# Will this change to a Trainium2 kernel pass its check?

The kernel runs 3 model parts in a row (glmedge, zamba, falcon3) on the 8 cores of one Trainium2 chip. It is written with Tile and Bass and kept as a source tree under src/, which a build step joins into one file. The check builds it, runs it in the instruction-level simulator with the race detector on, and compares the outputs with a reference. The source before the change passes.

## The change

~~~diff
--- a/src/common/sems.py
+++ b/src/common/sems.py
@@ -8,7 +8,7 @@
     oproj_pe oproj_dve oproj_act ss_pe ss_dve
     ffn_pe ffn_dve ffn_act down_pe down_dve down_act add_pe x2_dve x2_act
     zc_dve zc_act zp_pe zu_dve zn_dve dt_pe dt_dve dt_act run_pe run_dve run_tp run_act
-    cv_pe cv_act cv_dve lk_pe lk_act vd_pe vd_dve z_pe z_dve z_act
+    cv_pe cv_act cv_dve lk_pe lk_act vd_pe vd_dve z_pe zs_dve z_dve z_act
     fd_pe fd_act fd_dve mx_pe gt_dve gt_act zo_pe zo_dve zo_act za_pe x3_dve
     kt_pe kt_dve kt_act fx_dve fx_act fx_pool fx_pe x3_here fin_here
     out_pe out_act y_sent yo_done sent told
--- a/src/common/vectors.py
+++ b/src/common/vectors.py
@@ -14,7 +14,7 @@
         k.sp.dma_start(out=tile[:], in_=k.ins["glmedge_" + name].rearrange("(b p) i -> p b i", p=128)).then_inc(k.s.angles, 16)
 def load(k):
     t, ins = k.t, k.ins
-    put = lambda out, source: k.pool.dma_start(out=out, in_=source).then_inc(k.s.small, 16)
+    put = lambda out, source: k.sp.dma_start(out=out, in_=source).then_inc(k.s.small, 16)
     put(t.xown[:], ins["glmedge_x"].rearrange("(b p) d -> p b d", p=128)[:, :, bass.ds(k.pid * 256, 256)])
     for row, n, name in ((GM, 2, "glmedge_g_m"), (ZA, 2, "zamba_g_a"), (GO, 4, "zamba_g_o"), (FA, 2, "falcon3_g_a")):
         put(t.rows[row:row + n, :], ins[name].rearrange("(m p) -> m p", p=128))
--- a/src/falcon3/final.py
+++ b/src/falcon3/final.py
@@ -10,7 +10,7 @@
     a, b = (t.fsum[:, i, :].rearrange("p (h n i) -> p n h i", h=2, n=16) for i in range(2))
     k.dve.tensor_tensor(out=t.fy[:], in0=a, in1=b, op=OP.add).then_inc(s.fx_dve, 1)
     k.pe.wait_ge(s.fx_dve, 25)
-    k.pe.wait_ge(s.z_dve, 6)
+    k.pe.wait_ge(s.z_dve, 3)
     k.pe.wait_ge(s.fd_act, 12)
     for j, bank in enumerate(BANKS):
         ps = k.bank[bank].bitcast(BF16)
--- a/src/falcon3/loads.py
+++ b/src/falcon3/loads.py
@@ -1,4 +1,4 @@
-from src.common import exchange, stream
+from src.common import stream
 from src.falcon3 import plan
 def _cache(k, slots, name, free):
     out = []
@@ -8,7 +8,6 @@
         out.append((slot, free[i], [(to[:, a:a + 4, :], of[:, a:a + 4, :]) for a in (0, 4)]))
     return out
 def keys(k):
-    k.sp.wait_ge(k.s.recv[exchange.X2][2], 16)
     return _cache(k, plan.K, "k_past", (None, (k.s.down_pe, 12)))
 def loads(k):
     s, w = k.s, lambda name: k.ins["falcon3_" + name].rearrange("(k p) c -> p k c", p=128)
--- a/src/glmedge/down.py
+++ b/src/glmedge/down.py
@@ -1,15 +1,19 @@
 from src.common import exchange, norm, outputs, partial, stream, vectors
 from src.common.types import AF, OP
-from src.glmedge import plan
+from src.glmedge import ffn, plan
 def project(k, b, span):
     t, s = k.t, k.s
     if (b, span[0]) == (0, 0):
         for i in range(3):
             k.pe.wait_ge(s.full[plan.WD[i]], plan.FULL_WD[i])
-        k.pe.wait_ge(s.ffn_dve, 21)
+        k.pe.wait_ge(s.att_pt, 3)
+        k.pe.wait_ge(s.att_mix, 3)
+        k.pe.wait_ge(s.ss_dve, 2)
+    if span[0] == 0:
+        k.pe.wait_ge(s.ffn_dve, ffn.READY[b])
     weights = lambda j: stream.view(k, plan.WD[j // 2], 2, 2048)[:, j % 2, :]
     features = [t.hid[:, j, b * 128:(b + 1) * 128] for j in range(6)]
-    partial.groups(k, b, b, span, (0, 1, 2, 3), weights, features, (s.down_pe, s.down_act, s.down_dve))
+    partial.groups(k, b, b, span, (0, 1, 2), weights, features, (s.down_pe, s.down_act, s.down_dve))
     if span[-1] == 3:
         k.pool.wait_ge(s.down_act, 2 * b + 2)
         k.pool.wait_ge(s.down_dve, 2 * b + 2)
@@ -17,7 +21,7 @@
 def add(k, b):
     t, s, cols, ps = k.t, k.s, slice(b * 128, (b + 1) * 128), k.bank[6 + b % 2]
     k.pe.wait_ge(s.recv[exchange.PART][b], 16)
-    k.pe.wait_ge(s.ffn_dve, 17)
+    k.pe.wait_ge(s.ffn_dve, 17 if b else 14)
     if b == 2:
         k.pe.wait_ge(s.ss_dve, 4)
     partial.add(k, exchange.PART, b, ps[:, 0:256]).then_inc(s.add_pe, 1)
--- a/src/glmedge/ffn.py
+++ b/src/glmedge/ffn.py
@@ -1,12 +1,9 @@
 from src.common import exchange, matmul, norm, stream
 from src.common.types import AF, OP
 from src.glmedge import plan
-BLOCK_BANKS = (4, 6, 7)
-BANKS = {2: (0, 1), 3: (2, 3), 4: (4, 6), 5: (0, 1)}
-def _x(k, c, b):
-    return exchange.place(k, exchange.X1, b)[:, c // 2, c % 2 * 128:c % 2 * 128 + 128]
-def _weights(k, up, j):
-    return stream.area(k, plan.WGU[j // 3], 3, 2, 16, 384)[:, up, :, j % 3 * 128:j % 3 * 128 + 128]
+STEPS = ((0, 0), (1, 0), (0, 1), (1, 1), (2, 0), (2, 1))
+READY = (9, 12, 18)
+BANKS = ((4, 6), (7, 3))
 def statistics(k, b):
     k.act.preload_act_table_set(norm.TABLE)
     k.act.wait_ge(k.s.recv[exchange.X1][b], 16)
@@ -14,54 +11,35 @@
 def spread(k, b):
     k.pe.wait_ge(k.s.own_act, 2)
     norm.spread(k, 3 + b, 5, 3 * b + 9)
-def project_block(k, b):
-    s = k.s
-    if b == 0:
+def project(k, f):
+    s, (b, half) = k.s, STEPS[f]
+    if f in (0, 2):
         for up in range(2):
-            k.pe.wait_ge(s.full[plan.WGU[0] + up], 32)
+            k.pe.wait_ge(s.full[plan.WGU[half] + up], 32)
+    if f == 0:
         k.pe.wait_ge(s.att_act, 6)
-    k.pe.wait_ge(s.recv[exchange.X1][b], 16)
-    for up in range(2):
-        for j in range(2):
-            w = _weights(k, up, j)
-            pairs = [(w[:, c, :], _x(k, c, b)) for c in range(16)]
-            last = matmul.run(k, k.bank[BLOCK_BANKS[b]][:, (2 * up + j) * 128:(2 * up + j + 1) * 128], pairs)
-    last.then_inc(s.ffn_pe, 1)
-def project(k, j):
-    s = k.s
-    if j == 2:
-        k.pe.wait_ge(s.att_mix, 3)
-    elif j == 3:
+    elif f == 1:
         k.pe.wait_ge(s.ss_dve, 3)
     else:
-        k.pe.wait_ge(s.ffn_dve, {4: 5, 5: 11}[j])
+        k.pe.wait_ge(s.ffn_dve, 3 * f - 4)
+    k.pe.wait_ge(s.recv[exchange.X1][b], 16)
+    x, w = exchange.place(k, exchange.X1, b), stream.area(k, plan.WGU[half], 3, 2, 16, 384)
     for up in range(2):
-        if j == 3:
-            k.pe.wait_ge(s.full[plan.WGU[1] + up], 32)
-        w, ps = _weights(k, up, j), k.bank[BANKS[j][up]]
-        for b in range(3):
-            last = matmul.run(k, ps[:, b * 128:(b + 1) * 128], [(w[:, c, :], _x(k, c, b)) for c in range(16)])
+        for j in range(3):
+            pairs = [(w[:, up, c, j * 128:(j + 1) * 128], x[:, c // 2, c % 2 * 128:c % 2 * 128 + 128]) for c in range(16)]
+            last = matmul.run(k, k.bank[BANKS[f % 2][up]][:, j * 128:(j + 1) * 128], pairs)
         last.then_inc(s.ffn_pe, 1)
-def _finish(k, step, silu, gs, us, out):
-    k.act.wait_ge(k.s.ffn_dve, 3 * step + 1)
-    k.act.activation(silu, gs, AF.Silu).then_inc(k.s.ffn_act, 1)
-    k.dve.wait_ge(k.s.ffn_act, step + 1)
-    k.dve.wait_ge(k.s.ffn_dve, 3 * step + 2)
-    k.dve.tensor_tensor(out=out, in0=silu, in1=us, op=OP.mult).then_inc(k.s.ffn_dve, 1)
-def activate_block(k, b):
-    t, s, i, ps = k.t, k.s, b % 2, k.bank[BLOCK_BANKS[b]]
-    pair = lambda a: a.rearrange("p (j t) -> p j t", j=2)
-    bc = t.bc[:, 3 + b, :].unsqueeze(1).to_broadcast([128, 2, 128])
+def activate(k, f):
+    t, s, i, (b, half) = k.t, k.s, f % 2, STEPS[f]
+    three = lambda a: a.rearrange("p (j t) -> p j t", j=3)
+    bc = t.bc[:, 3 + b, :].unsqueeze(1).to_broadcast([128, 3, 128])
     k.dve.wait_ge(s.bc_act, 4 + b)
-    k.dve.wait_ge(s.ffn_pe, b + 1)
     for up, to in ((0, t.gs), (1, t.us)):
-        k.dve.tensor_tensor(out=pair(to[:, i, 0:256]), in0=pair(ps[:, up * 256:up * 256 + 256]), in1=bc, op=OP.mult).then_inc(s.ffn_dve, 1)
-    _finish(k, b, pair(t.silu[:, i, 0:256]), pair(t.gs[:, i, 0:256]), pair(t.us[:, i, 0:256]), t.hid[:, 0:2, b * 128:(b + 1) * 128])
-def activate(k, j):
-    t, s, i, step = k.t, k.s, (j + 1) % 2, j + 1
-    rows = t.bc[:, 3:6, :].rearrange("p b t -> p (b t)")
-    for up, to in ((0, t.gs), (1, t.us)):
-        k.dve.wait_ge(s.ffn_pe, 2 * j + up)
-        k.dve.tensor_tensor(out=to[:, i], in0=k.bank[BANKS[j][up]][:, 0:384], in1=rows, op=OP.mult).then_inc(s.ffn_dve, 1)
-    _finish(k, step, t.silu[:, i], t.gs[:, i], t.us[:, i], t.hid[:, j, :])
+        k.dve.wait_ge(s.ffn_pe, 2 * f + up + 1)
+        k.dve.tensor_tensor(out=three(to[:, i]), in0=three(k.bank[BANKS[i][up]][:, 0:384]), in1=bc, op=OP.mult).then_inc(s.ffn_dve, 1)
+    k.act.wait_ge(s.ffn_dve, 3 * f + 1)
+    k.act.activation(t.silu[:, i], t.gs[:, i], AF.Silu).then_inc(s.ffn_act, 1)
+    k.dve.wait_ge(s.ffn_act, f + 1)
+    k.dve.wait_ge(s.ffn_dve, 3 * f + 2)
+    k.dve.tensor_tensor(out=t.hid[:, 3 * half:3 * half + 3, b * 128:(b + 1) * 128], in0=three(t.silu[:, i]), in1=three(t.us[:, i]), op=OP.mult).then_inc(s.ffn_dve, 1)
 
--- a/src/glmedge/qkv.py
+++ b/src/glmedge/qkv.py
@@ -1,22 +1,23 @@
 from src.common import consts, matmul, stream
 from src.common.types import AF, OP
 from src.glmedge import plan
-def project(k, b, part):
+def project(k, b, i):
     t, s, ps = k.t, k.s, k.bank[2 + b % 2]
     kv, q = stream.view(k, plan.WKV, 2, 16, 128), stream.view(k, plan.WQ, 16, 256)
-    x = t.xg[:, :, b * 128:(b + 1) * 128]
-    if part == 0:
+    x, out = t.xg[:, :, b * 128:(b + 1) * 128], ps[:, i * 128:(i + 1) * 128]
+    if i == 0:
         if b == 0:
             k.pe.wait_ge(s.full[plan.WKV], 32)
-            k.pe.wait_ge(s.full[plan.WQ], 32)
         elif b == 2:
             k.pe.wait_ge(s.v_act, 1)
         k.pe.wait_ge(s.prep_dve, 4 * b + 4)
-        for i, w in enumerate((kv[:, 0], q[:, :, 0:128])):
-            matmul.run(k, ps[:, i * 128:(i + 1) * 128], [(w[:, c, :], x[:, c, :]) for c in range(16)])
+    elif (i, b) == (1, 0):
+        k.pe.wait_ge(s.full[plan.WQ], 32)
+    if i < 3:
+        w = kv[:, 0] if i == 0 else q[:, :, i * 128 - 128:i * 128]
+        matmul.run(k, out, [(w[:, c, :], x[:, c, :]) for c in range(16)])
         return
-    matmul.run(k, ps[:, 256:384], [(q[:, c, 128:256], x[:, c, :]) for c in range(16)])
-    matmul.run(k, ps[:, 384:512], [(x[:, c, :], kv[:, 1, c, :]) for c in range(16)]).then_inc(s.qkv_pe, 1)
+    matmul.run(k, out, [(x[:, c, :], kv[:, 1, c, :]) for c in range(16)]).then_inc(s.qkv_pe, 1)
     k.act.wait_ge(s.qkv_pe, b + 1)
     if b == 2:
         k.act.wait_ge(s.qkv_dve, 3)
--- a/src/schedule.py
+++ b/src/schedule.py
@@ -15,9 +15,10 @@
     for b in range(3):
         prep.fetch(k, b)
     vectors.angles(k)
-    for layer_loads in (loads.first, loads.early, vectors.steps, loads.late, zloads.early, floads.keys, floads.loads, floads.last):
+    stream.emit(k, loads.first(k))
+    vectors.load(k)
+    for layer_loads in (loads.early, vectors.steps, loads.late, zloads.early, zloads.last, floads.keys, floads.loads, floads.last):
         stream.emit(k, layer_loads(k))
-    vectors.load(k)
     k.act.preload_act_table_set(norm.TABLE)
     consts.emit(k)
     prep.gain(k)
@@ -31,30 +32,34 @@
     norm.spread(k, 0, 5, 6, 3)
     prep.scale_tables(k)
     prep.warm(k, 40)
-    qkv.project(k, 0, 0)
-    qkv.project(k, 0, 1)
+    for i in range(4):
+        qkv.project(k, 0, i)
     qkv.values(k, 0)
     qkv.project(k, 1, 0)
     qkv.rotate(k, 0)
     qkv.project(k, 1, 1)
-    qkv.values(k, 1)
+    qkv.project(k, 1, 2)
     attention.scores(k, 0)
     attention.exponents(k, 0)
     attention.divide(k, 0)
-    prep.own(k)
+    qkv.project(k, 1, 3)
+    qkv.values(k, 1)
     qkv.project(k, 2, 0)
     qkv.rotate(k, 1)
     attention.transpose(k, 0)
     qkv.project(k, 2, 1)
+    attention.mix(k, 0)
+    qkv.project(k, 2, 2)
     attention.scores(k, 1)
-    attention.mix(k, 0)
     attention.exponents(k, 1)
+    attention.divide(k, 1)
+    qkv.project(k, 2, 3)
+    qkv.values(k, 2)
+    attention.transpose(k, 1)
     qkv.rotate(k, 2)
-    qkv.values(k, 2)
-    attention.divide(k, 1)
+    attention.mix(k, 1)
+    prep.own(k)
     attention.scores(k, 2)
-    attention.transpose(k, 1)
-    attention.mix(k, 1)
     attention.exponents(k, 2)
     attention.divide(k, 2)
     oproj.project(k, 0)
@@ -62,56 +67,65 @@
     attention.mix(k, 2)
     oproj.residual(k, 0)
     oproj.project(k, 1)
+    oproj.hand_over(k, 0)
     oproj.residual(k, 1)
-    oproj.hand_over(k, 0)
     oproj.project(k, 2)
+    oproj.hand_over(k, 1)
     oproj.residual(k, 2)
-    oproj.hand_over(k, 1)
+    ffn.statistics(k, 0)
+    ffn.project(k, 0)
     oproj.hand_over(k, 2)
     oproj.tell(k)
-    ffn.statistics(k, 0)
-    ffn.project_block(k, 0)
     ffn.spread(k, 0)
-    ffn.activate_block(k, 0)
+    ffn.activate(k, 0)
     for b in (1, 2):
         ffn.statistics(k, b)
-        ffn.project_block(k, b)
+        ffn.project(k, b)
         ffn.spread(k, b)
-        ffn.activate_block(k, b)
-    for j in range(2, 6):
-        ffn.project(k, j)
-        ffn.activate(k, j)
+        ffn.activate(k, b)
+    ffn.project(k, 3)
+    ffn.activate(k, 3)
+    down.project(k, 0, FRONT + REAR)
+    ffn.project(k, 4)
+    ffn.activate(k, 4)
+    down.project(k, 1, FRONT)
+    down.add(k, 0)
+    down.project(k, 1, REAR)
+    ffn.project(k, 5)
+    down.hand_over(k, 0)
+    ffn.activate(k, 5)
     zprep.emit(k)
-    down.project(k, 0, FRONT + REAR)
-    down.project(k, 1, FRONT + REAR)
-    down.add(k, 0)
     down.project(k, 2, FRONT)
-    down.hand_over(k, 0)
+    down.add(k, 1)
     down.project(k, 2, REAR)
-    down.add(k, 1)
+    down.hand_over(k, 1)
 def zamba_front(k):
     project.statistics(k, 0)
-    project.project(k, 0, 0)
-    down.hand_over(k, 1)
-    project.project(k, 0, 1)
+    for part in range(2):
+        project.project(k, 0, part)
     dt.project(k, 0)
+    project.spread(k, 0)
+    project.scale(k, 0)
+    project.gate(k, 0, 0)
     down.add(k, 2)
     down.tell(k)
-    project.spread(k, 0)
-    project.scale(k, 0)
-    project.statistics(k, 1)
-    project.project(k, 1, 0)
+    project.gate(k, 0, 1)
     down.hand_over(k, 2)
     for b in range(2):
         down.store(k, b)
-    project.project(k, 1, 1)
+    project.statistics(k, 1)
+    for part in range(2):
+        project.project(k, 1, part)
     dt.project(k, 1)
     project.spread(k, 1)
     project.scale(k, 1)
     zprep.factors(k)
+    project.gate_scale(k, 0)
+    for part in range(2):
+        project.gate(k, 1, part)
     project.statistics(k, 2)
-    project.project(k, 2, 0)
-    project.project(k, 2, 1)
+    for part in range(2):
+        project.project(k, 2, part)
     dt.project(k, 2)
     dt.softplus(k)
     project.spread(k, 2)
@@ -124,8 +138,6 @@
     for i in range(4, 6):
         conv.convolve(k, i)
     link.products(k)
-    for part in range(2):
-        project.gate(k, 0, part)
     for r in range(3):
         link.values(k, r)
 def zamba_back(k):
@@ -134,7 +146,7 @@
         scan.fade(k, 0, g, 0)
         turn(g)
     project.gate_silu(k, 0)
-    project.gate(k, 1, 0)
+    project.gate_scale(k, 1)
     scan.mix(k, 0, 0)
     scan.mix(k, 0, 1)
     gate.emit(k, 0)
@@ -151,13 +163,13 @@
     turn(5, 6)
     scan.fade(k, 1, 1, 1)
     turn(7, 8)
-    project.gate(k, 1, 1)
+    project.gate(k, 2, 0)
     project.gate_silu(k, 1)
     scan.mix(k, 1, 0)
     scan.mix(k, 1, 1)
     gate.emit(k, 1)
-    for part in range(2):
-        project.gate(k, 2, part)
+    project.gate(k, 2, 1)
+    project.gate_scale(k, 2)
     project.gate_silu(k, 2)
     zoproj.add(k, 0)
     turn(9, 10)
--- a/src/zamba/dt.py
+++ b/src/zamba/dt.py
@@ -3,7 +3,7 @@
 def project(k, b):
     s = k.s
     if b == 0:
-        k.pe.wait_ge(s.ffn_dve, 16)
+        k.pe.wait_ge(s.ffn_dve, 17)
         k.pe.wait_ge(s.steps, 16)
     x = exchange.place(k, exchange.X2, b)
     pairs = [(x[:, c // 2, c % 2 * 128:c % 2 * 128 + 128], k.t.wdt[:, c, :]) for c in range(16)]
--- a/src/zamba/gate.py
+++ b/src/zamba/gate.py
@@ -12,7 +12,7 @@
     k.dve.wait_ge(s.gt_dve, 4 * b + 1)
     k.dve.tensor_tensor(out=t.ga[:], in0=k.bank[4][:], in1=t.skipv[:], op=OP.add).then_inc(s.gt_dve, 1)
     k.dve.wait_ge(s.gt_dve, 4 * b + 2)
-    k.dve.wait_ge(s.z_dve, 2 * b + 2)
+    k.dve.wait_ge(s.z_dve, b + 1)
     k.dve.wait_ge(s.gt_act, b)
     k.dve.tensor_tensor(out=t.gg[:], in0=t.ga[:], in1=t.sz[:, b % 2, :], op=OP.mult).then_inc(s.gt_dve, 1)
     k.dve.wait_ge(s.gt_dve, 4 * b + 3)
--- a/src/zamba/loads.py
+++ b/src/zamba/loads.py
@@ -1,5 +1,5 @@
 import concourse.bass as bass
-from src.common import stream
+from src.common import exchange, stream
 from src.zamba import plan
 def _halves(k, slots, of, free):
     out = []
@@ -12,11 +12,14 @@
     u, pair = k.ins["zamba_w_u"].rearrange("(k p) c -> p k c", p=128), k.pid // 2
     to = stream.view(k, plan.PG, 16, 128)
     out = [(plan.PG, (s.oproj_pe, 3), [(to[:, :, 64 * i:64 * i + 64], u[:, :, bass.ds(pair * 64 + c, 64)]) for i, c in enumerate((4096, 4352))])]
-    out += _halves(k, plan.V, u[:, :, bass.ds(k.pid * 512, 512)], ((s.qkv_pe, 3), (s.ffn_pe, 5)))
+    out += _halves(k, plan.V, u[:, :, bass.ds(k.pid * 512, 512)], ((s.qkv_pe, 3), (s.ffn_pe, 10)))
     out += _halves(k, plan.Z, k.ins["zamba_w_z"].rearrange("(k p) c -> p k c", p=128), (None, None))
-    of = k.ins["zamba_w_o"].rearrange("(j p) c -> p j c", p=128)
+    return out
+def last(k):
+    k.sp.wait_ge(k.s.recv[exchange.X2][2], 16)
+    of, out = k.ins["zamba_w_o"].rearrange("(j p) c -> p j c", p=128), []
     for i, slot in enumerate(plan.O):
         to = stream.view(k, slot, 2, 2048)
-        out.append((slot, (s.ffn_pe, 11), [(to[:, j], of[:, 2 * i + j]) for j in range(2)]))
+        out.append((slot, None, [(to[:, j], of[:, 2 * i + j]) for j in range(2)]))
     return out
 
--- a/src/zamba/plan.py
+++ b/src/zamba/plan.py
@@ -1,6 +1,7 @@
 from src.common.types import BF16, F32
 PLAN = [
-    ("diag", "scratch", 0, [128, 5, 4, 128], BF16), ("zs", "scratch", 0, [128, 512], F32), ("sz", "scratch", 2048, [128, 2, 512], BF16),
+    ("diag", "scratch", 0, [128, 5, 4, 128], BF16), ("sz", "scratch", 2048, [128, 2, 512], BF16),
+    ("zs", "gather", 20576, [128, 2, 512], BF16),
     ("skipv", "scratch", 4096, [128, 512], BF16),
     ("u", "scratch", 5120, [128, 5, 388], BF16), ("pz", "scratch", 5120, [128, 4, 512], BF16),
     ("uT", "scratch", 9216, [128, 4, 384], BF16), ("pg", "scratch", 12288, [64, 2, 384], BF16), ("link", "scratch", 13824, [128, 3, 384], BF16),
--- a/src/zamba/prep.py
+++ b/src/zamba/prep.py
@@ -4,7 +4,7 @@
 def emit(k):
     t, s = k.t, k.s
     made = lambda i: i.then_inc(s.zc_dve, 1)
-    k.dve.wait_ge(s.ffn_dve, 21)
+    k.dve.wait_ge(s.ffn_dve, 18)
     k.dve.wait_ge(s.own_act, 2)
     for b in range(5):
         for j in range(4):
--- a/src/zamba/project.py
+++ b/src/zamba/project.py
@@ -43,25 +43,30 @@
         if b == 0:
             for i in range(2):
                 k.pe.wait_ge(s.full[plan.Z[i]], plan.FULL_Z[i])
-            k.pe.wait_ge(s.cv_dve, 3)
-        else:
-            k.pe.wait_ge(s.z_dve, 2 * b - 1)
+        k.pe.wait_ge(s.x2_dve, 4)
+        k.pe.wait_ge(s.ss_dve, 5)
+        k.pe.wait_ge(s.zs_dve, b)
     for j in (2 * part, 2 * part + 1):
-        last = matmul.run(k, k.bank[0][:, j * 128:(j + 1) * 128], [(_weights(k, plan.Z, c, slice(j * 128, j * 128 + 128)), _x(k, c, b)) for c in range(16)])
+        last = matmul.run(k, k.bank[7][:, j * 128:(j + 1) * 128], [(_weights(k, plan.Z, c, slice(j * 128, j * 128 + 128)), _x(k, c, b)) for c in range(16)])
     if part:
         last.then_inc(s.z_pe, 1)
+def gate_scale(k, b):
+    t, s = k.t, k.s
+    k.dve.wait_ge(s.z_pe, b + 1)
+    k.dve.wait_ge(s.x2_dve, 9)
+    if b == 2:
+        k.dve.wait_ge(s.z_dve, 1)
+    k.dve.tensor_tensor(out=t.zs[:, b % 2, :].rearrange("p (j t) -> p j t", j=4), in0=k.bank[7].rearrange("p (j t) -> p j t", j=4),
+                        in1=t.bc[:, b, :].unsqueeze(1).to_broadcast([128, 4, 128]), op=OP.mult).then_inc(s.zs_dve, 1)
 def gate_silu(k, b):
     t, s = k.t, k.s
-    k.dve.wait_ge(s.z_pe, b + 1)
-    k.dve.wait_ge(s.z_dve, 2 * b)
+    k.act.wait_ge(s.zs_dve, b + 1)
+    k.act.wait_ge(s.cv_dve, 6)
+    k.act.wait_ge(s.z_dve, b)
+    k.act.activation(t.th[:], t.zs[:, b % 2, :], AF.Tanh, scale=0.5).then_inc(s.z_act, 1)
+    k.dve.wait_ge(s.z_act, b + 1)
     k.dve.wait_ge(s.cv_pe, 6)
-    k.dve.tensor_tensor(out=t.zs[:].rearrange("p (j t) -> p j t", j=4), in0=k.bank[0][:].rearrange("p (j t) -> p j t", j=4),
-                        in1=t.bc[:, b, :].unsqueeze(1).to_broadcast([128, 4, 128]), op=OP.mult).then_inc(s.z_dve, 1)
-    k.act.wait_ge(s.z_dve, 2 * b + 1)
-    k.act.wait_ge(s.cv_dve, 6)
-    k.act.activation(t.th[:], t.zs[:], AF.Tanh, scale=0.5).then_inc(s.z_act, 1)
-    k.dve.wait_ge(s.z_act, b + 1)
     if b == 2:
         k.dve.wait_ge(s.gt_dve, 3)
-    k.dve.scalar_tensor_tensor(out=t.sz[:, b % 2, :], in0=t.th[:], scalar=1.0, in1=t.zs[:], op0=OP.add, op1=OP.mult).then_inc(s.z_dve, 1)
+    k.dve.scalar_tensor_tensor(out=t.sz[:, b % 2, :], in0=t.th[:], scalar=1.0, in1=t.zs[:, b % 2, :], op0=OP.add, op1=OP.mult).then_inc(s.z_dve, 1)
 
~~~

## Review

The change moves gate projection to bank 7, places zs in the gather area, reorders loads and drops waits. Which order does src/schedule.py hold before the change from the feed-forward blocks on, and which statements of zamba_front and zamba_back stay?

~~~text
$ cat -n src/schedule.py | sed -n '80,159p'
80	        ffn.activate_block(k, b)
81	    for j in range(2, 6):
82	        ffn.project(k, j)
83	        ffn.activate(k, j)
84	    zprep.emit(k)
85	    down.project(k, 0, FRONT + REAR)
86	    down.project(k, 1, FRONT + REAR)
87	    down.add(k, 0)
88	    down.project(k, 2, FRONT)
89	    down.hand_over(k, 0)
90	    down.project(k, 2, REAR)
91	    down.add(k, 1)
92	def zamba_front(k):
93	    project.statistics(k, 0)
94	    project.project(k, 0, 0)
95	    down.hand_over(k, 1)
96	    project.project(k, 0, 1)
97	    dt.project(k, 0)
98	    down.add(k, 2)
99	    down.tell(k)
100	    project.spread(k, 0)
101	    project.scale(k, 0)
102	    project.statistics(k, 1)
103	    project.project(k, 1, 0)
104	    down.hand_over(k, 2)
105	    for b in range(2):
106	        down.store(k, b)
107	    project.project(k, 1, 1)
108	    dt.project(k, 1)
109	    project.spread(k, 1)
110	    project.scale(k, 1)
111	    zprep.factors(k)
112	    project.statistics(k, 2)
113	    project.project(k, 2, 0)
114	    project.project(k, 2, 1)
115	    dt.project(k, 2)
116	    dt.softplus(k)
117	    project.spread(k, 2)
118	    project.scale(k, 2)
119	    down.store(k, 2)
120	    dt.run(k)
121	    for i in range(4):
122	        conv.convolve(k, i)
123	    dt.turn(k)
124	    for i in range(4, 6):
125	        conv.convolve(k, i)
126	    link.products(k)
127	    for part in range(2):
128	        project.gate(k, 0, part)
129	    for r in range(3):
130	        link.values(k, r)
131	def zamba_back(k):
132	    turn = lambda *which: [keys.turn(k, i) for i in which]
133	    for g in range(2):
134	        scan.fade(k, 0, g, 0)
135	        turn(g)
136	    project.gate_silu(k, 0)
137	    project.gate(k, 1, 0)
138	    scan.mix(k, 0, 0)
139	    scan.mix(k, 0, 1)
140	    gate.emit(k, 0)
141	    scan.fade(k, 1, 0, 0)
142	    turn(2)
143	    scan.fade(k, 1, 0, 1)
144	    turn(3, 4)
145	    zoproj.project(k, 0, FRONT)
146	    gate.sums(k, 0)
147	    zoproj.project(k, 0, REAR)
148	    for b in range(3):
149	        outputs.arrived(k, 0, b)
150	    scan.fade(k, 1, 1, 0)
151	    turn(5, 6)
152	    scan.fade(k, 1, 1, 1)
153	    turn(7, 8)
154	    project.gate(k, 1, 1)
155	    project.gate_silu(k, 1)
156	    scan.mix(k, 1, 0)
157	    scan.mix(k, 1, 1)
158	    gate.emit(k, 1)
159	    for part in range(2):
~~~

zs moves from scratch to gather. Which lines of src/ place tiles in scratch, gather or other areas, with which offsets and shapes?

~~~text
$ grep -rnE '"(scratch|gather|[a-z_0-9]+)", "[a-z]+", [0-9]+, \[|AREAS|gather|scratch' src
src/common/norm.py:4:    ("ss", "state", 13824, [128, 12], F32), ("rs", "state", 13888, [128, 12], F32), ("eight", "state", 13952, [128, 8], F32),
src/common/norm.py:5:    ("bc", "state", 9216, [128, 6, 128], F32),
src/common/norm.py:7:def gathered(k, n, parts, width, eps):
src/common/outputs.py:2:PLAN = [("nat", "state", 12288, [128, 3, 256], BF16)]
src/common/arena.py:16:    "const": (CONST, STATE), "state": (STATE, MESSAGE), "message": (MESSAGE, GATHER), "gather": (GATHER, WEIGHTS),
src/common/arena.py:17:    "weights": (WEIGHTS, KEYS), "keys": (KEYS, SCRATCH), "scratch": (SCRATCH, END),
src/common/stream.py:5:    ("weights", "weights", 0, [128, LATE, SLOT_BYTES // 2], BF16),
src/common/stream.py:6:    ("late", "gather", exchange.SPARE, [128, SLOT_BYTES // 2], BF16),
src/common/consts.py:3:    ("ident", "const", 0, [128, 128], BF16), ("identf", "const", 256, [128, 128], F32), ("tri", "const", 768, [128, 128], F32),
src/common/consts.py:4:    ("onesf", "const", 1280, [128, 128], F32), ("ones", "const", 1792, [128, 128], BF16), ("mask", "const", 2048, [128, 128], BF16),
src/common/consts.py:5:    ("maskT", "const", 2304, [128, 128], BF16), ("perm", "const", 2560, [128, 128], BF16), ("pick", "const", 2816, [128, 8, 128], BF16),
src/common/consts.py:6:    ("eps6", "const", 6112, [128, 1], F32), ("eps5", "const", 6144, [128, 1], F32),
src/common/util.py:4:from concourse.kernels.custom_comms.mesh import tile_mesh_allgather_device, tile_mesh_alltoall_device
src/common/util.py:43:    def gather(self, every, mine):
src/common/util.py:45:        tile_mesh_allgather_device(self.tc, every, mine, "R p c -> S p R c", replica_groups=GROUPS)
src/common/util.py:77:        self.gather(every[:], mine[:].rearrange("p b c -> p (b c)"))
src/common/vectors.py:4:    ("rows", "const", 4864, [32, 128], BF16), ("vec", "const", 5120, [128, 32], F32), ("heads", "const", 5248, [128, 3, 8], BF16),
src/common/vectors.py:5:    ("gain", "const", 5312, [128, 16], BF16), ("gainf", "const", 5344, [128, 16], F32), ("wdt", "const", 5408, [128, 16, 8], BF16),
src/common/vectors.py:6:    ("cosn", "const", 5664, [128, 3, 32], BF16), ("sinn", "const", 5856, [128, 3, 32], BF16), ("xown", "state", 12288, [128, 3, 256], BF16),
src/common/exchange.py:10:    ("g_mix", "gather", 0, [128, 3, 8, 256], BF16), ("g_x2", "gather", 0, [128, 3, 8, 258], BF16),
src/common/exchange.py:11:    ("g_x1", "gather", 12384, [128, 3, 8, 258], BF16), ("g_part", "gather", 24768, [128, 3, 8, 258], BF16),
src/common/exchange.py:12:    ("m_mix", "message", 0, [128, 3, 256], BF16), ("m_x1", "message", 1536, [128, 3, 258], BF16),
src/common/exchange.py:13:    ("m_x2", "message", 3104, [128, 3, 258], BF16), ("m_part", "message", 4672, [128, 2, 8, 258], BF16),
src/zamba/layer.py:53:        env.gather(xA[:], msg[:])
src/zamba/layer.py:136:        env.gather(gA[:], msg2[:])
src/zamba/project.py:28:    norm.gathered(k, 6 + b, exchange.sums(k, exchange.X2, b), 2048, k.t.eps5)
src/zamba/plan.py:3:    ("diag", "scratch", 0, [128, 5, 4, 128], BF16), ("zs", "scratch", 0, [128, 512], F32), ("sz", "scratch", 2048, [128, 2, 512], BF16),
src/zamba/plan.py:4:    ("skipv", "scratch", 4096, [128, 512], BF16),
src/zamba/plan.py:5:    ("u", "scratch", 5120, [128, 5, 388], BF16), ("pz", "scratch", 5120, [128, 4, 512], BF16),
src/zamba/plan.py:6:    ("uT", "scratch", 9216, [128, 4, 384], BF16), ("pg", "scratch", 12288, [64, 2, 384], BF16), ("link", "scratch", 13824, [128, 3, 384], BF16),
src/zamba/plan.py:7:    ("vd", "scratch", 16128, [128, 3, 512], BF16), ("ez", "scratch", 19200, [128, 2, 512], BF16),
src/zamba/plan.py:8:    ("ga", "state", 0, [128, 512], BF16), ("gg", "state", 1024, [128, 512], BF16), ("gq", "state", 2048, [128, 4, 128], BF16),
src/zamba/plan.py:9:    ("zy", "state", 3072, [128, 2, 128], F32), ("nrun", "state", 4096, [128, 384], BF16), ("th", "state", 4864, [128, 512], BF16),
src/zamba/plan.py:10:    ("dx", "state", 5888, [128, 3, 8], F32), ("dl", "state", 5984, [128, 3, 8], F32), ("dt", "state", 6080, [128, 3, 8], F32),
src/zamba/plan.py:11:    ("dh", "state", 6176, [128, 3, 8], F32), ("da", "state", 6272, [128, 3, 8], F32), ("dr", "state", 6368, [128, 3, 8], F32),
src/zamba/plan.py:12:    ("split", "state", 6464, [128, 2, 3, 24], BF16), ("ea", "state", 6752, [128, 8], F32), ("skip", "state", 6784, [128, 4], BF16),
src/zamba/plan.py:13:    ("go", "state", 6816, [128, 4], BF16), ("run", "state", 6848, [128, 384], BF16),
src/zamba/plan.py:14:    ("mg", "message", 0, [128, 2, 4, 128], BF16),
src/zamba/plan.py:15:    ("x3", "message", 12928, [128, 2, 384], BF16),
src/zamba/oproj.py:25:    norm.gathered(k, 9 + b, exchange.sums(k, exchange.ZPART, b), 4096, t.eps5)
(58 lines in all)
~~~

Which lines of src/ name PSUM banks, directly or through constants?

~~~text
$ grep -rnE 'bank\[|BANK|k\.bank' src
src/common/norm.py:18:    t, s, ps = k.t, k.s, k.bank[bank][:, first:first + 128 * count]
src/common/partial.py:7:        ps, before = k.bank[banks[i % len(banks)]], i - len(banks)
src/zamba/link.py:5:    places = [k.bank[6][:, 0:384], k.bank[7][:, 0:256], k.bank[7][:, 256:384]]
src/zamba/link.py:12:    t, s, half = k.t, k.s, k.bank[1 + r][:].bitcast(BF16)
src/zamba/project.py:21:        matmul.run(k, k.bank[b % 2][:, j * 128:(j + 1) * 128], [(_weights(k, plan.V, c, slice(j * 128, j * 128 + 128)), _x(k, c, b)) for c in range(16)])
src/zamba/project.py:24:        matmul.run(k, k.bank[2 + b % 2][:, 0:128], [(w[:, c, :], _x(k, c, b)) for c in range(16)]).then_inc(s.zp_pe, 1)
src/zamba/project.py:38:    k.dve.tensor_tensor(out=t.u[:, 0:4, cols], in0=k.bank[b % 2][:].rearrange("p (j t) -> p j t", j=4), in1=t.bc[:, b, :].unsqueeze(1).to_broadcast([128, 4, 128]), op=OP.mult).then_inc(s.zu_dve, 1)
src/zamba/project.py:39:    k.dve.tensor_tensor(out=t.u[:, 4, cols], in0=k.bank[2 + b % 2][:, 0:128], in1=t.bc[:, b, :], op=OP.mult).then_inc(s.zu_dve, 1)
src/zamba/project.py:50:        last = matmul.run(k, k.bank[0][:, j * 128:(j + 1) * 128], [(_weights(k, plan.Z, c, slice(j * 128, j * 128 + 128)), _x(k, c, b)) for c in range(16)])
src/zamba/project.py:58:    k.dve.tensor_tensor(out=t.zs[:].rearrange("p (j t) -> p j t", j=4), in0=k.bank[0][:].rearrange("p (j t) -> p j t", j=4),
src/zamba/dt.py:10:    matmul.run(k, k.bank[4][:, 8 * b:8 * b + 8], pairs).then_inc(s.dt_pe, 1)
src/zamba/dt.py:16:        k.dve.scalar_tensor_tensor(out=t.dx[:, b, :], in0=k.bank[4][:, 8 * b:8 * b + 8], scalar=t.rs[:, 6 + b:7 + b], in1=t.heads[:, 0, :], op0=OP.mult, op1=OP.add).then_inc(s.dt_dve, 1)
src/zamba/dt.py:30:    t, s, ps = k.t, k.s, k.bank[4]
src/zamba/dt.py:48:    t, s, half = k.t, k.s, k.bank[4][:].bitcast(BF16)
src/zamba/gate.py:13:    k.dve.tensor_tensor(out=t.ga[:], in0=k.bank[4][:], in1=t.skipv[:], op=OP.add).then_inc(s.gt_dve, 1)
src/zamba/gate.py:28:    s, ps = k.s, k.bank[5][:, 384 + b:385 + b]
src/zamba/conv.py:8:        ps = k.bank[6 + i][0:64, 0:384]
src/zamba/conv.py:11:        ps = k.bank[i - 2][:, 0:384]
src/zamba/scan.py:10:    ps, cols, row = k.bank[2 + q % 2], slice(b * 128, b * 128 + 128), slice(r * 128, r * 128 + 128)
src/zamba/scan.py:45:        out = k.bank[4][64 * (h % 2):64 * (h % 2) + 64, h // 2 * 128:h // 2 * 128 + 128]
src/zamba/oproj.py:22:    t, s, cols, ps = k.t, k.s, slice(b * 128, (b + 1) * 128), k.bank[5]
src/zamba/oproj.py:39:    outputs.turn(k, 1, b, k.t.x3, k.bank[5][:])
src/glmedge/down.py:18:    t, s, cols, ps = k.t, k.s, slice(b * 128, (b + 1) * 128), k.bank[6 + b % 2]
src/glmedge/down.py:33:    s, ps = k.s, k.bank[6 + b % 2]
src/glmedge/down.py:46:    outputs.turn(k, 0, b, k.t.x2, k.bank[5][:])
src/glmedge/attention.py:11:        ps, u = k.bank[6 + h], 2 * b + h
src/glmedge/attention.py:24:        k.act.activation(t.p[:, u, :n], k.bank[6 + u % 2][:, :n], AF.Exp, bias=t.stat[:, 1, u:u + 1], scale=plan.SCALE, accum_out=t.stat[:, 2, u:u + 1]).then_inc(s.att_act, 1)
src/glmedge/attention.py:33:    t, s, half = k.t, k.s, k.bank[0][:].bitcast(BF16)
src/glmedge/attention.py:44:    t, s, ps = k.t, k.s, k.bank[1]
src/glmedge/ffn.py:4:BLOCK_BANKS = (4, 6, 7)
src/glmedge/ffn.py:5:BANKS = {2: (0, 1), 3: (2, 3), 4: (4, 6), 5: (0, 1)}
src/glmedge/ffn.py:28:            last = matmul.run(k, k.bank[BLOCK_BANKS[b]][:, (2 * up + j) * 128:(2 * up + j + 1) * 128], pairs)
src/glmedge/ffn.py:41:        w, ps = _weights(k, up, j), k.bank[BANKS[j][up]]
src/glmedge/ffn.py:52:    t, s, i, ps = k.t, k.s, b % 2, k.bank[BLOCK_BANKS[b]]
src/glmedge/ffn.py:65:        k.dve.tensor_tensor(out=to[:, i], in0=k.bank[BANKS[j][up]][:, 0:384], in1=rows, op=OP.mult).then_inc(s.ffn_dve, 1)
src/glmedge/qkv.py:5:    t, s, ps = k.t, k.s, k.bank[2 + b % 2]
src/glmedge/qkv.py:25:    t, s, ps = k.t, k.s, k.bank[4]
src/glmedge/qkv.py:43:    k.act.activation(k.t.v[:, b, :], k.bank[2 + b % 2][:, 384:512], AF.Copy, scale=k.t.rs[:, b:b + 1]).then_inc(k.s.v_act, 1)
src/glmedge/prep.py:24:        n, half = 4 * b + g, k.bank[g % 2][:].bitcast(BF16)
src/glmedge/prep.py:48:        k.pe.matmul(k.bank[7][:, 0:128], k.t.ones[:], k.t.ones[:], start=True, stop=True)
(55 lines in all)
~~~

Placement and bank lists were printed: src/glmedge/down.py adds in banks 6 and 7, src/zamba/link.py writes bank 7 and src/zamba/conv.py writes bank 6 + i. Hazards: bank 7 holding gate block 1, zs bytes, bank 3, ffn_dve counts, small loads. Which i of convolve uses bank 6 + i?

~~~text
$ cat -n src/zamba/conv.py | sed -n '1,23p'
1	from src.common.types import AF, OP
2	def convolve(k, i):
3	    t, s = k.t, k.s
4	    k.pe.wait_ge(s.zu_dve, 6)
5	    k.pe.wait_ge(s.ss_dve, 6)
6	    if i < 2:
7	        q = slice(64 * i, 64 * i + 64)
8	        ps = k.bank[6 + i][0:64, 0:384]
9	        steps = [(t.diag[q, 4, j, q], t.u[q, 4, 1 + j:385 + j]) for j in range(4)]
10	    else:
11	        ps = k.bank[i - 2][:, 0:384]
12	        steps = [(t.diag[:, i - 2, j, :], t.u[:, i - 2, 1 + j:385 + j]) for j in range(4)]
13	    for j, (lhsT, rhs) in enumerate(steps):
14	        last = k.pe.matmul(ps, lhsT, rhs, start=j == 0, stop=j == 3)
15	    last.then_inc(s.cv_pe, 1)
16	    th = t.th[0:ps.shape[0], 0:384]
17	    k.act.wait_ge(s.cv_pe, i + 1)
18	    k.act.wait_ge(s.cv_dve, i)
19	    k.act.activation(th, ps, AF.Tanh, scale=0.5).then_inc(s.cv_act, 1)
20	    k.dve.wait_ge(s.cv_act, i + 1)
21	    k.dve.wait_ge(s.ss_pe, 6)
22	    out = t.pg[:, i, :] if i < 2 else t.uT[:, i - 2, :]
23	    k.dve.scalar_tensor_tensor(out=out, in0=th, scalar=1.0, in1=ps, op0=OP.add, op1=OP.mult).then_inc(s.cv_dve, 1)
~~~

src/zamba/link.py names bank 7 as two places. What does products write there, and what does it wait for first?

~~~text
$ cat -n src/zamba/link.py | sed -n '1,20p'
1	from src.common.types import AF, BF16, OP
2	def products(k):
3	    t, s = k.t, k.s
4	    k.pe.wait_ge(s.cv_dve, 2)
5	    places = [k.bank[6][:, 0:384], k.bank[7][:, 0:256], k.bank[7][:, 256:384]]
6	    for r in range(3):
7	        k.pe.matmul(places[r], t.pg[:, 0, r * 128:(r + 1) * 128], t.pg[:, 1, r * 128:], start=True, stop=True).then_inc(s.lk_pe, 1)
8	    for r in range(3):
9	        k.act.wait_ge(s.lk_pe, (1, 3, 3)[r])
10	        k.act.activation(t.link[:, r, r * 128:], places[r], AF.Copy, scale=0.25).then_inc(s.lk_act, 1)
11	def values(k, r):
12	    t, s, half = k.t, k.s, k.bank[1 + r][:].bitcast(BF16)
13	    k.pe.wait_ge(s.cv_dve, 6)
14	    for b in range(4):
15	        last = k.pe.transpose(half[:, b * 128:(b + 1) * 128], t.uT[:, b, r * 128:(r + 1) * 128], t.ident[:])
16	    last.then_inc(s.vd_pe, 1)
17	    k.dve.wait_ge(s.vd_pe, r + 1)
18	    k.dve.wait_ge(s.dt_dve, 6)
19	    k.dve.tensor_tensor(out=t.vd[:, r, :].rearrange("p (h e) -> p h e", e=64), in0=half[:, 0:512].rearrange("p (h e) -> p h e", e=64),
20	                        in1=t.dh[:, r, :].unsqueeze(2).to_broadcast([128, 8, 64]), op=OP.mult).then_inc(s.vd_dve, 1)
~~~

Bank 7 receives gate block 1 in the new front, then convolve(1) and link products, while gate_scale(1) stands in zamba_back. src/zamba/project.py holds the old gate on bank 0. What do statistics, project, spread, scale and gate wait for on each engine?

~~~text
$ cat -n src/zamba/project.py | sed -n '1,66p'
1	from src.common import exchange, matmul, norm, stream
2	from src.common.types import AF, OP
3	from src.zamba import plan
4	def _weights(k, slots, c, cols):
5	    return stream.view(k, slots[c // 8], 8, 512)[:, c % 8, cols]
6	def _x(k, c, b):
7	    return exchange.place(k, exchange.X2, b)[:, c // 2, c % 2 * 128:c % 2 * 128 + 128]
8	def project(k, b, part):
9	    s = k.s
10	    if part == 0:
11	        if b == 0:
12	            k.pe.wait_ge(s.full[plan.PG], plan.FULL_PG)
13	            for i in range(2):
14	                k.pe.wait_ge(s.full[plan.V[i]], plan.FULL_V[i])
15	            k.pe.wait_ge(s.down_act, 6)
16	            k.pe.wait_ge(s.down_dve, 6)
17	        elif b == 2:
18	            k.pe.wait_ge(s.zu_dve, 2)
19	        k.pe.wait_ge(s.recv[exchange.X2][b], 16)
20	    for j in (2 * part, 2 * part + 1):
21	        matmul.run(k, k.bank[b % 2][:, j * 128:(j + 1) * 128], [(_weights(k, plan.V, c, slice(j * 128, j * 128 + 128)), _x(k, c, b)) for c in range(16)])
22	    if part:
23	        w = stream.view(k, plan.PG, 16, 128)
24	        matmul.run(k, k.bank[2 + b % 2][:, 0:128], [(w[:, c, :], _x(k, c, b)) for c in range(16)]).then_inc(s.zp_pe, 1)
25	def statistics(k, b):
26	    k.act.preload_act_table_set(norm.TABLE)
27	    k.act.wait_ge(k.s.recv[exchange.X2][b], 16)
28	    norm.gathered(k, 6 + b, exchange.sums(k, exchange.X2, b), 2048, k.t.eps5)
29	def spread(k, b):
30	    if b > 0:
31	        k.pe.wait_ge(k.s.out_act, 2)
32	    norm.spread(k, 6 + b, 5, 18 + 3 * b)
33	def scale(k, b):
34	    t, s, cols = k.t, k.s, slice(4 + b * 128, 132 + b * 128)
35	    k.dve.wait_ge(s.zc_dve, 21)
36	    k.dve.wait_ge(s.bc_act, 7 + b)
37	    k.dve.wait_ge(s.zp_pe, b + 1)
38	    k.dve.tensor_tensor(out=t.u[:, 0:4, cols], in0=k.bank[b % 2][:].rearrange("p (j t) -> p j t", j=4), in1=t.bc[:, b, :].unsqueeze(1).to_broadcast([128, 4, 128]), op=OP.mult).then_inc(s.zu_dve, 1)
39	    k.dve.tensor_tensor(out=t.u[:, 4, cols], in0=k.bank[2 + b % 2][:, 0:128], in1=t.bc[:, b, :], op=OP.mult).then_inc(s.zu_dve, 1)
40	def gate(k, b, part):
41	    s = k.s
42	    if part == 0:
43	        if b == 0:
44	            for i in range(2):
45	                k.pe.wait_ge(s.full[plan.Z[i]], plan.FULL_Z[i])
46	            k.pe.wait_ge(s.cv_dve, 3)
47	        else:
48	            k.pe.wait_ge(s.z_dve, 2 * b - 1)
49	    for j in (2 * part, 2 * part + 1):
50	        last = matmul.run(k, k.bank[0][:, j * 128:(j + 1) * 128], [(_weights(k, plan.Z, c, slice(j * 128, j * 128 + 128)), _x(k, c, b)) for c in range(16)])
51	    if part:
52	        last.then_inc(s.z_pe, 1)
53	def gate_silu(k, b):
54	    t, s = k.t, k.s
55	    k.dve.wait_ge(s.z_pe, b + 1)
56	    k.dve.wait_ge(s.z_dve, 2 * b)
57	    k.dve.wait_ge(s.cv_pe, 6)
58	    k.dve.tensor_tensor(out=t.zs[:].rearrange("p (j t) -> p j t", j=4), in0=k.bank[0][:].rearrange("p (j t) -> p j t", j=4),
59	                        in1=t.bc[:, b, :].unsqueeze(1).to_broadcast([128, 4, 128]), op=OP.mult).then_inc(s.z_dve, 1)
60	    k.act.wait_ge(s.z_dve, 2 * b + 1)
61	    k.act.wait_ge(s.cv_dve, 6)
62	    k.act.activation(t.th[:], t.zs[:], AF.Tanh, scale=0.5).then_inc(s.z_act, 1)
63	    k.dve.wait_ge(s.z_act, b + 1)
64	    if b == 2:
65	        k.dve.wait_ge(s.gt_dve, 3)
66	    k.dve.scalar_tensor_tensor(out=t.sz[:, b % 2, :], in0=t.th[:], scalar=1.0, in1=t.zs[:], op0=OP.add, op1=OP.mult).then_inc(s.z_dve, 1)
~~~

zs moves to gather offset 20576, and g_x1 starts at 12384 there. Which offsets and sizes do the exchange tiles and the SPARE slot have?

~~~text
$ cat -n src/common/exchange.py | sed -n '1,24p'
1	from src.common.types import BF16, F32, GROUPS, I32
2	MIX, X1, PART, X2, ZPART = range(5)
3	KIND = ("mix", "x1", "part", "x2", "zpart")
4	TO_EACH = (False, False, True, False, True)
5	WIDTH = (256, 258, 258, 258, 258)
6	BYTES = 3 * 3 * 8 * 258 * 2
7	SPARE = 12384
8	CREDITS = 2
9	PLAN = [
10	    ("g_mix", "gather", 0, [128, 3, 8, 256], BF16), ("g_x2", "gather", 0, [128, 3, 8, 258], BF16),
11	    ("g_x1", "gather", 12384, [128, 3, 8, 258], BF16), ("g_part", "gather", 24768, [128, 3, 8, 258], BF16),
12	    ("m_mix", "message", 0, [128, 3, 256], BF16), ("m_x1", "message", 1536, [128, 3, 258], BF16),
13	    ("m_x2", "message", 3104, [128, 3, 258], BF16), ("m_part", "message", 4672, [128, 2, 8, 258], BF16),
14	]
15	def place(k, kind, b):
16	    return (k.t.g_mix, k.t.g_x1, k.t.g_part, k.t.g_x2, k.t.g_part)[kind][:, b]
17	def sums(k, kind, b):
18	    return place(k, kind, b)[:, :, 256:258].bitcast(F32).rearrange("p r o -> p (r o)")
19	def send(k, kind, b, message, sent, first=False):
20	    to = place(k, kind, b)[:, :, 0:message.shape[-1]].bitcast(I32)
21	    way = dict(rearrange="R p S c -> S p R c") if TO_EACH[kind] else dict(repeat="R p c -> S p R c")
22	    k.pool.remote_dma_broadcast_einops(to, message.bitcast(I32), remote_sem=k.s.recv[kind][b], local_sem=sent, bir_kernel_barrier=GROUPS if first else None, **way)
23	def tell(k, c, kind):
24	    k.pool.remote_sem_update_broadcast(k.s.credit[c], k.s.told, release=[place(k, kind, b) for b in range(3)])
~~~

g_x1 spans gather 12384 to 24768. Queue waits change in src/zamba/loads.py. How does src/common/stream.py issue a load, and which address has the late slot?

~~~text
$ cat -n src/common/stream.py | sed -n '1,25p'
1	from src.common import exchange
2	from src.common.types import BF16
3	SLOTS, SLOT_BYTES, LATE = 12, 8192, 11
4	PLAN = [
5	    ("weights", "weights", 0, [128, LATE, SLOT_BYTES // 2], BF16),
6	    ("late", "gather", exchange.SPARE, [128, SLOT_BYTES // 2], BF16),
7	]
8	def view(k, slot, *dims):
9	    flat = k.t.weights[:, slot, :] if slot < LATE else k.t.late[:]
10	    n = 1
11	    for d in dims:
12	        n *= d
13	    names = " ".join(f"d{j}" for j in range(len(dims)))
14	    return flat[:, 0:n].rearrange(f"p ({names}) -> p {names}", **{f"d{j}": d for j, d in enumerate(dims)})
15	def area(k, slot, count, *dims):
16	    flat = k.t.weights[:, slot:slot + count, :].rearrange("p s c -> p (s c)")
17	    names = " ".join(f"d{j}" for j in range(len(dims)))
18	    return flat.rearrange(f"p ({names}) -> p {names}", **{f"d{j}": d for j, d in enumerate(dims)})
19	def emit(k, loads):
20	    for slot, free, parts in loads:
21	        if free is not None:
22	            k.sp.wait_ge(*free)
23	        assert len(parts) == 2
24	        for out, source in parts:
25	            k.sp.dma_start(out=out, in_=source).then_inc(k.s.full[slot], 16)
~~~

The slots of WGU, WD, WKV and WQ decide whether later loads overwrite weights in use. What does src/glmedge/plan.py place where?

~~~text
$ cat -n src/glmedge/plan.py | sed -n '1,16p'
1	from src.common.types import BF16, F32
2	SCALE = 0.088388348
3	PLAN = [
4	    ("x", "gather", 12384, [128, 3, 2048], BF16), ("xg", "gather", 24768, [128, 16, 384], BF16),
5	    ("xT", "state", 0, [128, 2, 384], BF16), ("xTg", "state", 1536, [128, 2, 384], F32), ("x1", "state", 4608, [128, 2, 384], F32),
6	    ("x2", "state", 7680, [128, 2, 384], BF16), ("hid", "message", 12928, [128, 6, 384], BF16),
7	    ("p", "keys", 0, [128, 6, 384], BF16), ("pT", "keys", 4608, [128, 2, 3, 384], BF16), ("junk", "keys", 9216, [128, 2048], BF16),
8	    ("cosd", "keys", 13312, [128, 3, 128], BF16), ("sind", "keys", 14080, [128, 3, 128], BF16), ("stat", "keys", 14848, [128, 4, 6], F32),
9	    ("cosT", "scratch", 0, [128, 384], F32), ("sinT", "scratch", 1536, [128, 384], F32), ("raw", "scratch", 3072, [128, 2, 3, 128], BF16),
10	    ("ra", "scratch", 5632, [128, 3, 128], F32), ("rb", "scratch", 7168, [128, 3, 128], F32), ("rot", "scratch", 8704, [128, 3, 384], BF16),
11	    ("v", "scratch", 11008, [128, 3, 128], BF16),
12	    ("gs", "scratch", 0, [128, 2, 384], F32), ("us", "scratch", 3072, [128, 2, 384], F32), ("silu", "scratch", 6144, [128, 2, 384], F32),
13	    ("sq", "scratch", 11776, [128, 2, 2, 128], BF16),
14	]
15	WKV, WQ, WO, WGU, WD = 0, 1, 2, (3, 6), (9, 10, 0)
16	FULL_WD = (32, 32, 64)
~~~

Which slots do PG, V, Z and O hold in src/zamba/plan.py?

~~~text
$ cat -n src/zamba/plan.py | sed -n '1,18p'
1	from src.common.types import BF16, F32
2	PLAN = [
3	    ("diag", "scratch", 0, [128, 5, 4, 128], BF16), ("zs", "scratch", 0, [128, 512], F32), ("sz", "scratch", 2048, [128, 2, 512], BF16),
4	    ("skipv", "scratch", 4096, [128, 512], BF16),
5	    ("u", "scratch", 5120, [128, 5, 388], BF16), ("pz", "scratch", 5120, [128, 4, 512], BF16),
6	    ("uT", "scratch", 9216, [128, 4, 384], BF16), ("pg", "scratch", 12288, [64, 2, 384], BF16), ("link", "scratch", 13824, [128, 3, 384], BF16),
7	    ("vd", "scratch", 16128, [128, 3, 512], BF16), ("ez", "scratch", 19200, [128, 2, 512], BF16),
8	    ("ga", "state", 0, [128, 512], BF16), ("gg", "state", 1024, [128, 512], BF16), ("gq", "state", 2048, [128, 4, 128], BF16),
9	    ("zy", "state", 3072, [128, 2, 128], F32), ("nrun", "state", 4096, [128, 384], BF16), ("th", "state", 4864, [128, 512], BF16),
10	    ("dx", "state", 5888, [128, 3, 8], F32), ("dl", "state", 5984, [128, 3, 8], F32), ("dt", "state", 6080, [128, 3, 8], F32),
11	    ("dh", "state", 6176, [128, 3, 8], F32), ("da", "state", 6272, [128, 3, 8], F32), ("dr", "state", 6368, [128, 3, 8], F32),
12	    ("split", "state", 6464, [128, 2, 3, 24], BF16), ("ea", "state", 6752, [128, 8], F32), ("skip", "state", 6784, [128, 4], BF16),
13	    ("go", "state", 6816, [128, 4], BF16), ("run", "state", 6848, [128, 384], BF16),
14	    ("mg", "message", 0, [128, 2, 4, 128], BF16),
15	    ("x3", "message", 12928, [128, 2, 384], BF16),
16	]
17	PG, V, Z, O = 2, (1, 3), (4, 5), (6, 7)
18	FULL_PG, FULL_V, FULL_Z, FULL_O = 64, (64, 64), (64, 32), (64, 64)
~~~

The loads on s.small change queue from pool to sp. Which tiles do they fill in src/common/vectors.py and what stood before them?

~~~text
$ cat -n src/common/vectors.py | sed -n '1,35p'
1	import concourse.bass as bass
2	from src.common.types import BF16, F32
3	PLAN = [
4	    ("rows", "const", 4864, [32, 128], BF16), ("vec", "const", 5120, [128, 32], F32), ("heads", "const", 5248, [128, 3, 8], BF16),
5	    ("gain", "const", 5312, [128, 16], BF16), ("gainf", "const", 5344, [128, 16], F32), ("wdt", "const", 5408, [128, 16, 8], BF16),
6	    ("cosn", "const", 5664, [128, 3, 32], BF16), ("sinn", "const", 5856, [128, 3, 32], BF16), ("xown", "state", 12288, [128, 3, 256], BF16),
7	]
8	GM, ZA, GO, FA, COS, SIN, TAPS = 0, 2, 4, 8, 10, 11, 12
9	SMALL = 16 * 16
10	def gain(k):
11	    k.sp.dma_start(out=k.t.gain[:], in_=k.ins["glmedge_g_a"].rearrange("(p k) -> p k", k=16)).then_inc(k.s.early, 16)
12	def angles(k):
13	    for tile, name in ((k.t.cosn, "cos"), (k.t.sinn, "sin")):
14	        k.sp.dma_start(out=tile[:], in_=k.ins["glmedge_" + name].rearrange("(b p) i -> p b i", p=128)).then_inc(k.s.angles, 16)
15	def load(k):
16	    t, ins = k.t, k.ins
17	    put = lambda out, source: k.pool.dma_start(out=out, in_=source).then_inc(k.s.small, 16)
18	    put(t.xown[:], ins["glmedge_x"].rearrange("(b p) d -> p b d", p=128)[:, :, bass.ds(k.pid * 256, 256)])
19	    for row, n, name in ((GM, 2, "glmedge_g_m"), (ZA, 2, "zamba_g_a"), (GO, 4, "zamba_g_o"), (FA, 2, "falcon3_g_a")):
20	        put(t.rows[row:row + n, :], ins[name].rearrange("(m p) -> m p", p=128))
21	    put(t.rows[COS:COS + 1, :], ins["falcon3_cos"][:, :])
22	    put(t.rows[SIN:SIN + 1, :], ins["falcon3_sin"][:, :])
23	    taps, pair = ins["zamba_taps"], k.pid // 2
24	    for b in range(4):
25	        put(t.rows[TAPS + 4 * b:TAPS + 4 * b + 4, :], taps[:, bass.ds(k.pid * 512 + b * 128, 128)])
26	    put(t.rows[TAPS + 16:TAPS + 20, 0:64], taps[:, bass.ds(pair * 64 + 4096, 64)])
27	    put(t.rows[TAPS + 16:TAPS + 20, 64:128], taps[:, bass.ds(pair * 64 + 4352, 64)])
28	    for i, name in enumerate(("dt_bias", "a_log", "skip")):
29	        put(t.heads[:, i, :], ins["zamba_" + name][:].unsqueeze(0).to_broadcast([128, 8]))
30	def steps(k):
31	    k.sp.dma_start(out=k.t.wdt[:], in_=k.ins["zamba_w_dt"].rearrange("(k p) c -> p k c", p=128)).then_inc(k.s.steps, 16)
32	    return []
33	def turn(k, half):
34	    k.pe.wait_ge(k.s.small, SMALL)
35	    k.pe.transpose(half, k.t.rows[:], k.t.ident[0:32, 0:32]).then_inc(k.s.vec_pe, 1)
~~~

In the printed lines conv.py 8 and link.py 5 write bank 7 after the new gate(1) and before gate_scale(1); SMALL is 16 times 16 and load has 16 puts. A foreign value in bank 7 matters by how memory is tracked. Does src/common/arena.py make one PSUM tensor or several?

~~~text
$ cat -n src/common/arena.py | sed -n '1,34p'
1	from types import SimpleNamespace
2	from src.common.types import BF16, F32
3	from src.common import consts, exchange, norm, outputs, stream, vectors
4	from src.falcon3 import plan as falcon3
5	from src.glmedge import plan as glmedge
6	from src.zamba import plan as zamba
7	FIRST, END = 16512, 229344
8	CONST = FIRST
9	STATE = CONST + 7168
10	MESSAGE = STATE + 14080
11	GATHER = MESSAGE + 17536
12	WEIGHTS = GATHER + exchange.BYTES
13	KEYS = WEIGHTS + stream.LATE * stream.SLOT_BYTES
14	SCRATCH = KEYS + 18720
15	REGIONS = {
16	    "const": (CONST, STATE), "state": (STATE, MESSAGE), "message": (MESSAGE, GATHER), "gather": (GATHER, WEIGHTS),
17	    "weights": (WEIGHTS, KEYS), "keys": (KEYS, SCRATCH), "scratch": (SCRATCH, END),
18	}
19	def place(nc):
20	    tensors, placed = SimpleNamespace(), []
21	    for plan in (consts.PLAN, vectors.PLAN, norm.PLAN, exchange.PLAN, stream.PLAN, outputs.PLAN, glmedge.PLAN, zamba.PLAN, falcon3.PLAN):
22	        for name, region, first, shape, dtype in plan:
23	            low, high = REGIONS[region]
24	            size = 2 if dtype == BF16 else 4
25	            for n in shape[1:]:
26	                size *= n
27	            assert low + first + size <= high, (name, low + first + size - high)
28	            tensor = nc.alloc_sbuf_tensor_at(name, shape, dtype, offset=low + first)
29	            setattr(tensors, name, tensor)
30	            placed.append(tensor)
31	    return tensors, placed
32	def banks(nc):
33	    psum = nc.alloc_psum_tensor("psum", [128, 8, 512], F32)
34	    return psum, [psum[:, i, :] for i in range(8)]
~~~

The PSUM is one tensor in arena.py line 33.

## Verdict

1. The change moves gate from bank 0 to bank 7, runs gate(0) and gate(1) in zamba_front, but reads block 1 by gate_scale(1) in zamba_back.
2. Before, gate(0) followed link.products and nothing else wrote bank 0 until gate_silu.
3. Now, after gate(1), convolve(1) writes rows 0 to 63, columns 0 to 383 of bank 7 (conv.py 8), and link.products writes columns 0 to 383 on all rows (link.py 5 to 7). No wait holds them for zs_dve 2.
4. These writes are ordered: gate(1) and products share the PE queue, and link.values makes DVE wait for vd_pe after them. So gate_scale(1) reads link products, without a race against these writes.
5. zs lies at gather 20576 to 22624, after the late slot (12384 + 8192 = 20576), in g_x1, whose readers finished through ffn_pe 12 and bc_act.
6. ffn_dve READY 9, 12, 18 match steps 2, 3, 5; bank 6 is free at 14, bank 7 at 16, and down.add waits for 14 and 17.
7. V slot 3 waits ffn_pe 10, after step 4, the last use of WGU half 0; O waits X2 block 2.
8. The 16 small loads match SMALL.
9. Wrong sz for block 1 weighs most and reaches the output.

Forecast: wrong values.

## The check

~~~text
tile_stack_glmedge_zamba_falcon3.py: 40 modules, 1542 lines
Relative error of output 0 in the simulator: 4.443e-03
Relative error of output 1 in the simulator: 4.379e-01
Relative error of output 2 in the simulator: 7.848e-03
E   AssertionError: relative error 4.378630e-01 > 2e-2 in output 1
E   assert 0.43786295881585535 < 0.02
1 failed
~~~

## Finding the cause

The run answered the open question: output 1 has relative error 4.379e-01, outputs 0 and 2 stay below 2e-2. Does reading gate block 1 out of bank 7 before convolve and link.products cure output 1?

The message names output 1 with relative error 4.378630e-01, above 2e-2. In src/schedule.py the change runs gate(k, 1, part) for both parts in zamba_front, leaving block 1 in PSUM bank 7, but emits gate_scale(k, 1) in zamba_back. Between them convolve(k, 1) writes bank 7, rows 0 to 63, columns 0 to 383 (conv.py 8), and link.products writes columns 0 to 255 and 256 to 383 on all rows (link.py 5 to 7). DVE then multiplies the link products there by t.bc into zs[1], gate_silu(1) turns them into sz[1], and gate.emit(1) multiplies by them. The old code kept the gate in bank 0. The line that set it off is the late gate_scale(k, 1).

~~~diff
--- a/src/schedule.py
+++ b/src/schedule.py
@@ -129,6 +129,7 @@
     dt.project(k, 2)
     dt.softplus(k)
     project.spread(k, 2)
+    project.gate_scale(k, 1)
     project.scale(k, 2)
     down.store(k, 2)
     dt.run(k)
@@ -146,7 +147,6 @@
         scan.fade(k, 0, g, 0)
         turn(g)
     project.gate_silu(k, 0)
-    project.gate_scale(k, 1)
     scan.mix(k, 0, 0)
     scan.mix(k, 0, 1)
     gate.emit(k, 0)
~~~

The check likely passes: gate_scale(1) stands on DVE before scale(2), whose zu_dve 6 convolve waits for, so bank 7 is read before it is overwritten. zs[1] is a buffer of its own until gate_silu(1). Output 1 should fall below 2e-2.

~~~text
tile_stack_glmedge_zamba_falcon3.py: 40 modules, 1542 lines
Relative error of output 0 in the simulator: 4.443e-03
Relative error of output 1 in the simulator: 6.790e-03
Relative error of output 2 in the simulator: 7.848e-03
1 passed
~~~

The fix was run again with one part left out at a time (lines of the changed kernel):
- src/schedule.py:132: needed; without it: E   concourse.bass_interp.DeadlockException: Deadlock detected!
- src/schedule.py:149: needed; without it: E   concourse.bass_interp.WorkerRaceCondition: Worker process crashed during simulation: 1 (exit code 1), 2 (exit code 1), 3 (exit code 1), 4 (exit code 1), 5 (exit code 1), 6 (exit code 1), 7 (exit c

## Why

In src/schedule.py the change emitted gate(k, 1, part) in zamba_front, so Zamba's gate block 1 lay in PSUM bank 7, but gate_scale(k, 1) in zamba_back. In between, convolve(k, 1) (src/zamba/conv.py line 8) and link.products (src/zamba/link.py lines 5 to 7) wrote columns 0 to 383 of that bank, the latter last and on all rows, so zs[1] was made from link products there. The first run failed in output 1 alone, at 4.379e-01. Moving that one call ahead of scale(k, 2), whose zu_dve count convolve awaits, brought it to 6.790e-03; no run isolates either writer. In the source before the change and in the version that passed, neither wrote the gate's bank between gate block 1 and its read by DVE; in the failing version both did.

Read before the verdict: src/schedule.py:80-159, src/zamba/conv.py:1-23, src/zamba/link.py:1-20, src/zamba/project.py:1-66, src/common/exchange.py:1-24, src/common/stream.py:1-25, src/glmedge/plan.py:1-16, src/zamba/plan.py:1-18, src/common/vectors.py:1-35, src/common/arena.py:1-34.
